# Will this change to a Trainium2 kernel pass its check?

The kernel runs 3 model parts in a row (ditxl, bertb, codegen350) on the 8 cores of one Trainium2 chip. It is written with Tile and Bass and kept as a source tree under src/, which a build step joins into one file. The check builds it, runs it in the instruction-level simulator with the race detector on, and compares the outputs with a reference. The source before the change passes.

## The change

~~~diff
--- a/src/bertb/config.py
+++ b/src/bertb/config.py
@@ -9,6 +9,4 @@
     return rank if rank < 6 else rank - 6
 B_V, B_O, G_A, B_A, B_DOWN, G_M, B_M, B_Q, B_K = 0, 6, 12, 18, 24, 30, 36, 42, 44
 C_GA, C_BA, C_UP, ROWS = 46, 54, 62, 66
-BROWS, WQKV, WO = 18, 20, 23
-WUP, WDN = (25, 26), (27, 28)
 
--- a/src/bertb/ff.py
+++ b/src/bertb/ff.py
@@ -1,7 +1,7 @@
 from src.common import exchange
 from src.common.kernel import ACT, ALU
 from src.common.norm_t import Norm, affine, center, copies, mean_pe, scaled, variance
-from src.common.stream import RING
+from src.common.stream import landed
 from src.bertb import config as c
 UP, OWN, OTHER, STATS = (4, 5, 6), (0, 4), (7, 5), (6, 7)
 PER = c.V // 3
@@ -21,8 +21,7 @@
         for i in range(PER):
             m = (PER * q + i) % c.HC
             pe.matmul(at(q, i), t.b_up[:], t.ident[: c.HC, m : m + 1].to_broadcast([c.HC, c.L]), start=i == 0, stop=False, skip_group_check=True)
-    for n in c.WUP:
-        pe.wait_ge(k.ring[n % RING], 16 * (n // RING + 1))
+    landed(k, pe, "b_wup")
     for q in range(3):
         for i in range(PER):
             v = PER * q + i
@@ -50,8 +49,7 @@
 def down(k):
     t, s, pe, act, dve = k.t, k.s, k.pe, k.act, k.dve
     half = lambda banks, a: k.bank(banks[a])[:, : 3 * c.L].rearrange("p (f l) -> p f l", l=c.L)
-    for n in c.WDN:
-        pe.wait_ge(k.ring[n % RING], 16 * (n // RING + 1))
+    landed(k, pe, "b_wdn")
     pe.wait_ge(s.up_act, 10)
     pe.wait_ge(s.bu_act, 1)
     for a in range(2):
--- a/src/bertb/load.py
+++ b/src/bertb/load.py
@@ -1,4 +1,4 @@
-from src.common.stream import issue, issue_by_rank
+from src.common.stream import cut, issue, issue_by_rank
 from src.bertb import config as c
 ROW_DMAS = 10
 def rows(k):
@@ -17,13 +17,10 @@
         at = slice(128 * c.pair(rank), 128 * c.pair(rank) + 128)
         small = [(t.b_rows[i : i + 2, :64], g("b_" + n)[at].rearrange("(h e) -> h e", e=64)) for i, n in ((c.B_Q, "q"), (c.B_K, "k"))]
         return small + [(t.b_wqkv[:, i], g("w_" + n)[:, at].rearrange("(k p) n -> p k n", p=128)) for i, n in enumerate("qkv")]
-    issue_by_rank(k, c.BROWS, 5, mine)
-    issue(k, c.WO, [(t.b_wo[:], g("w_o").rearrange("(k p) n -> p k n", p=128))])
-def ff(k, first, name, tile):
-    w, n = k.ins["bertb_" + name].rearrange("(k p) n -> p k n", p=128), tile.shape[1] // 2
-    issue(k, first, [(tile[:, n * i : n * i + n], w[:, n * i : n * i + n]) for i in range(2)])
+    issue_by_rank(k, "b_wqkv", 5, mine)
+    issue(k, "b_wo", *cut(t.b_wo, g("w_o").rearrange("(k p) n -> p k n", p=128)))
 def up(k):
-    ff(k, c.WUP[0], "w_up", k.t.b_wup)
+    issue(k, "b_wup", *cut(k.t.b_wup, k.ins["bertb_w_up"].rearrange("(k p) n -> p k n", p=128)))
 def down(k):
-    ff(k, c.WDN[0], "w_down", k.t.b_wdn)
+    issue(k, "b_wdn", *cut(k.t.b_wdn, k.ins["bertb_w_down"].rearrange("(k p) n -> p k n", p=128)))
 
--- a/src/bertb/oproj.py
+++ b/src/bertb/oproj.py
@@ -1,7 +1,7 @@
 from src.common import exchange
 from src.common.kernel import ALU, BF
 from src.common.norm_t import Norm, affine, center, copies, mean_pe, scaled, variance
-from src.common.stream import RING
+from src.common.stream import landed
 from src.bertb import config as c
 TURN, GROUP, STATS = 0, (4, 5), (6, 7)
 def residual(k):
@@ -21,7 +21,7 @@
     last.then_inc(s.bo_pe, 1)
     dve.wait_ge(s.bo_pe, 1)
     dve.tensor_tensor(t.b_mT[:], ps, t.b_cols[:, c.B_V : c.B_V + 6].unsqueeze(2).to_broadcast([128, c.KC, c.L]), ALU.add).then_inc(s.bo_dve, 1)
-    pe.wait_ge(k.ring[c.WO % RING], 16 * (c.WO // RING + 1))
+    landed(k, pe, "b_wo")
     pe.wait_ge(s.bo_dve, 2)
     for g in range(2):
         out = k.bank(GROUP[g])[:, : 3 * c.L]
--- a/src/bertb/qkv.py
+++ b/src/bertb/qkv.py
@@ -1,6 +1,6 @@
 from src.common import exchange
 from src.common.kernel import ACT, ALU, BF
-from src.common.stream import RING
+from src.common.stream import landed
 from src.bertb import config as c
 from src.bertb.load import ROW_DMAS
 BANKS = (0, 4, 5)
@@ -8,8 +8,7 @@
     t, s, pe = k.t, k.s, k.pe
     pe.wait_ge(s.own_dve, 2)
     pe.wait_ge(s.rows_b, 16 * ROW_DMAS)
-    for i in (c.BROWS, c.BROWS + 1):
-        pe.wait_ge(k.ring[i % RING], 16 * (i // RING + 1))
+    landed(k, pe, "b_wqkv")
     ps = k.bank(bank, dt=BF)[:, : c.ROWS]
     pe.transpose(ps, t.b_rows[:], t.ident[: c.ROWS, : c.ROWS]).then_inc(s.bc_pe, 1)
     k.dve.wait_ge(s.bc_pe, 1)
@@ -30,9 +29,6 @@
     exchange.gather(k, t.b_xa[:, :, f, :], t.d_y[:, 0, f, :], (s.x_hand0, s.x_hand1)[p], "R p k l -> S p R k l")
 def products(k):
     t, s, pe = k.t, k.s, k.pe
-    for i in range(3):
-        w = c.WQKV + i
-        pe.wait_ge(k.ring[w % RING], 16 * (w // RING + 1))
     pe.wait_ge(s.dn_dve, 9)
     for p in range(2):
         pe.wait_ge((s.x_hand0, s.x_hand1)[p], exchange.RECV)
--- a/src/codegen350/config.py
+++ b/src/codegen350/config.py
@@ -5,5 +5,4 @@
 EPS = 1e-5
 PIECE = 24
 GROUP = 8
-KEYS = (30, 31, 24, 29)
 
--- a/src/codegen350/ff.py
+++ b/src/codegen350/ff.py
@@ -1,12 +1,13 @@
 from src.common import exchange
 from src.common.kernel import ACT
 from src.codegen350 import config as c
+from src.codegen350.load import COUNTS
 HID, SHARE, SUM = 3, (4, 5), 6
 def up(k, first, last_chunk):
     t, s, pe = k.t, k.s, k.pe
     ps = k.bank(HID)[:, : 4 * c.B].rearrange("p (m b) -> p m b", m=4)
     if first == 0:
-        pe.wait_ge(s.late_u, 16)
+        pe.wait_ge(s.late_u, COUNTS["late_u"])
     for m in range(first, last_chunk):
         for j in range(c.KC):
             last = pe.matmul(ps[:, m, :], t.c_wup[:, j, 128 * m : 128 * m + 128], t.c_hT[:, j, :], start=j == 0, stop=j == c.KC - 1)
--- a/src/codegen350/keys.py
+++ b/src/codegen350/keys.py
@@ -1,5 +1,5 @@
 from src.common.kernel import BF
-from src.common.stream import RING
+from src.common.stream import landed
 from src.codegen350 import config as c
 GROUPS = c.B // c.GROUP
 def tile(k, b):
@@ -14,8 +14,7 @@
     first = c.GROUP * ORDER[r]
     v, i = tile(k, first)
     if i == 0:
-        n = c.KEYS[first // c.PIECE]
-        pe.wait_ge(k.ring[n % RING], 16 * (n // RING + 1))
+        landed(k, pe, f"c_k{first // c.PIECE}")
     ps = k.bank(bank, dt=BF)
     for b in range(c.GROUP):
         last = pe.transpose(ps[:, 128 * b : 128 * b + 128], v[:, i + b, :], k.t.ident[:])
--- a/src/codegen350/load.py
+++ b/src/codegen350/load.py
@@ -1,4 +1,4 @@
-from src.common.stream import issue
+from src.common.stream import cut, issue
 from src.codegen350 import config as c
 def rows(k):
     t, sp, g = k.t, k.sp, lambda n: k.ins["codegen350_" + n]
@@ -8,18 +8,20 @@
     src = k.ins["codegen350_" + name][c.PIECE * i : c.PIECE * (i + 1)]
     return tile[:], src.rearrange("b h (p two) e -> (h p) b (two e)", two=2)
 def keys(k, i):
-    issue(k, c.KEYS[i], [piece(k, "k_past", i, (k.t.c_k0, k.t.c_k1, k.t.c_k2, k.t.c_k3)[i])])
-COUNTS = {"late_f": 48, "late_v": 64}
+    issue(k, f"c_k{i}", piece(k, "k_past", i, (k.t.c_k0, k.t.c_k1, k.t.c_k2, k.t.c_k3)[i]))
+COUNTS = {"late_q": 48, "late_u": 32, "late_f": 16 * (4 + 8), "late_v": 64}
+def late(k, sem, dmas):
+    for dst, src in dmas:
+        k.sp.dma_start(dst, src).then_inc(sem, 16)
 def qkv(k):
-    for i, n in enumerate("qkv"):
-        k.sp.dma_start(k.t.c_wqkv[:, i], k.ins["codegen350_w_" + n].rearrange("(k p) n -> p k n", p=128)).then_inc(k.s.late_q, 16)
+    late(k, k.s.late_q, [(k.t.c_wqkv[:, i], k.ins["codegen350_w_" + n].rearrange("(k p) n -> p k n", p=128)) for i, n in enumerate("qkv")])
 def ff(k, i):
     dst, name = ((k.t.c_wup, "w_up"), (k.t.c_wdn, "w_down"))[i]
-    k.sp.dma_start(dst[:], k.ins["codegen350_" + name].rearrange("(k p) n -> p k n", p=128)).then_inc((k.s.late_u, k.s.late_f)[i], 16)
+    late(k, (k.s.late_u, k.s.late_f)[i], cut(dst, k.ins["codegen350_" + name].rearrange("(k p) n -> p k n", p=128)))
 def values(k, i):
-    k.sp.dma_start(*piece(k, "v_past", i, (k.t.c_v0, k.t.c_v1, k.t.c_v2, k.t.c_v3)[i])).then_inc(k.s.late_v, 16)
+    late(k, k.s.late_v, [piece(k, "v_past", i, (k.t.c_v0, k.t.c_v1, k.t.c_v2, k.t.c_v3)[i])])
 def out(k):
     src = k.ins["codegen350_w_o"].rearrange("(h e) n -> e h n", h=2)
     for i in range(2):
-        k.sp.dma_start(k.t.c_wo[64 * i : 64 * i + 64], src).then_inc(k.s.late_f, 16)
+        late(k, k.s.late_f, cut(k.t.c_wo[64 * i : 64 * i + 64], src))
 
--- a/src/codegen350/qkv.py
+++ b/src/codegen350/qkv.py
@@ -2,6 +2,7 @@
 from src.common.kernel import ALU
 from src.common.norm_t import Norm, affine, center, mean_pe, scaled, variance
 from src.codegen350 import config as c
+from src.codegen350.load import COUNTS
 BANKS = {"q": 4, "k": 6, "v": 7, "qr": 0, "kr": 6}
 STATS = (0, 4)
 def hand_over(k):
@@ -28,7 +29,7 @@
     for i, n in enumerate("qkv"):
         ps = k.bank(BANKS[n])[:, : c.B]
         if i == 0:
-            pe.wait_ge(s.late_q, 48)
+            pe.wait_ge(s.late_q, COUNTS["late_q"])
         for j in range(c.KC):
             if i == 0:
                 pe.wait_ge(s.cl_dve, 5 + j)
--- a/src/common/kernel.py
+++ b/src/common/kernel.py
@@ -13,6 +13,7 @@
         self.t = place_all(nc, plan)
         self.psum = psum
         self.ring = [getattr(self.s, n) for n in STREAM]
+        self.counts, self.landed = [0] * len(STREAM), {}
     def bank(self, b, n=1, dt=F32):
         v = self.psum[:, b * BANK : (b + n) * BANK]
         return v if dt == F32 else v.bitcast(dt)
--- a/src/common/stream.py
+++ b/src/common/stream.py
@@ -1,15 +1,26 @@
 RING = 8
 NAMES = [f"stream{i}" for i in range(RING)]
-def issue(k, first, loads):
-    for i, (dst, src) in enumerate(loads, first):
-        if i >= RING:
-            k.sp.wait_ge(k.ring[i % RING], 16 * (i // RING))
-        k.sp.dma_start(dst, src).then_inc(k.ring[i % RING], 16)
-def issue_by_rank(k, first, count, loads_of):
-    for i in range(first, first + count):
-        if i >= RING:
-            k.sp.wait_ge(k.ring[i % RING], 16 * (i // RING))
+PIECE = 256
+def cut(dst, src, n=PIECE):
+    return [(dst[:, :, a : a + n], src[:, :, a : a + n]) for a in range(0, dst.shape[2], n)]
+def begin(k, name, dmas):
+    i = len(k.landed)
+    sem, count = k.ring[i % RING], k.counts[i % RING]
+    if count:
+        k.sp.wait_ge(sem, count)
+    k.counts[i % RING] = count + 16 * dmas
+    k.landed[name] = sem, count + 16 * dmas
+    return sem
+def issue(k, name, *dmas):
+    sem = begin(k, name, len(dmas))
+    for dst, src in dmas:
+        k.sp.dma_start(dst, src).then_inc(sem, 16)
+def issue_by_rank(k, name, count, dmas_of):
+    sem = begin(k, name, count)
     for arm in k.sp.switch_core_id(n=128):
-        for i, (dst, src) in enumerate(loads_of(arm.logical % 8), first):
-            k.sp.dma_start(dst, src).then_inc(k.ring[i % RING], 16)
+        for dst, src in dmas_of(arm.logical % 8):
+            k.sp.dma_start(dst, src).then_inc(sem, 16)
+def landed(k, engine, *names):
+    for n in names:
+        engine.wait_ge(*k.landed[n])
 
--- a/src/ditxl/config.py
+++ b/src/ditxl/config.py
@@ -11,5 +11,4 @@
 AUG = 96
 M1, M2 = 18, 36
 B_MOD, B_O, B_DOWN, B_V, B_UP, B_Q, B_K, ROWS = 0, 36, 45, 54, 63, 68, 70, 72
-X, WM1, WK, WO, WM2, XO, WUP, WDN = (0, 1, 4, 5, 6, 7), 2, 8, 9, 11, 13, 15, 16
 
--- a/src/ditxl/down.py
+++ b/src/ditxl/down.py
@@ -1,6 +1,6 @@
 from src.common import exchange
 from src.common.kernel import ALU
-from src.common.stream import RING
+from src.common.stream import landed
 from src.ditxl import config as c
 BANKS = ((0, 4, 5), (2, 3, 1))
 SUM_BANKS = ((6, 7, 6), (1, 2, 1))
@@ -8,8 +8,7 @@
     t, s, pe, dve = k.t, k.s, k.pe, k.dve
     if first == 0:
         if u == 0:
-            for i in (c.WDN, c.WDN + 1):
-                pe.wait_ge(k.ring[i % RING], 16 * (i // RING + 1))
+            landed(k, pe, "d_wdn")
             pe.wait_ge(s.op1_act, 6)
         else:
             dve.wait_ge(s.sent_ff, 3 * exchange.SENT)
--- a/src/ditxl/load.py
+++ b/src/ditxl/load.py
@@ -1,4 +1,4 @@
-from src.common.stream import RING, issue, issue_by_rank
+from src.common.stream import cut, issue, issue_by_rank, landed
 from src.ditxl import config as c
 def early(k):
     t, act, g = k.t, k.act, lambda n: k.ins["ditxl_" + n]
@@ -7,8 +7,8 @@
     act.dma_start(t.d_cond[1:2, :16], g("cond")[:, 128:144]).then_inc(k.s.rows_m, 16)
     act.dma_start(t.d_rows1[:], g("b_mod")[0 : 2 * c.D].rearrange("(n p) -> n p", p=128)).then_inc(k.s.rows_1, 16)
 def short_rows(k):
-    t, g, x = k.t, lambda n: k.ins["ditxl_" + n].rearrange("(k p) n -> p k n", p=128), c.X[3]
-    k.act.wait_ge(k.ring[x % RING], 16 * (x // RING + 1))
+    t, g = k.t, lambda n: k.ins["ditxl_" + n].rearrange("(k p) n -> p k n", p=128)
+    landed(k, k.act, "d_x3")
     k.act.dma_start(t.d_wqkv[:, 0], g("w_q")).then_inc(k.s.w_q, 16)
 def late_rows(k):
     g = k.ins["ditxl_w_v"].rearrange("(k p) n -> p k n", p=128)
@@ -31,20 +31,25 @@
 def first(k):
     t, g = k.t, lambda n: k.ins["ditxl_" + n]
     x, wm, one = g("x").rearrange("(p j) d -> p j d", j=c.NT), g("w_mod"), 128 * c.M1
-    tile = lambda j: (t.d_x[:, j, :], x[:, j, :])
-    issue(k, c.X[0], [tile(0), tile(1), (t.d_wm1[:], wm[0:128, :one]), (t.d_wm1b[:], wm[128:144, :one]), tile(2), tile(3), tile(4), tile(5)])
+    tile = lambda j: issue(k, f"d_x{j}", (t.d_x[:, j, :], x[:, j, :]))
+    tile(0), tile(1)
+    issue(k, "d_wm1", (t.d_wm1[:], wm[0:128, :one]))
+    issue(k, "d_wm1b", (t.d_wm1b[:], wm[128:144, :one]))
+    for j in range(2, c.NT):
+        tile(j)
     k.sp.wait_ge(k.s.x_m1, 16)
-    issue(k, c.WK, [(t.d_wqkv[:, 1], g("w_k").rearrange("(k p) n -> p k n", p=128))])
+    issue(k, "d_wk", (t.d_wqkv[:, 1], g("w_k").rearrange("(k p) n -> p k n", p=128)))
 def second(k):
     t, g = k.t, lambda n: k.ins["ditxl_" + n]
     kp = lambda w: w.rearrange("(k p) n -> p k n", p=128)
-    wm, one, wo, wdn = g("w_mod"), 128 * c.M1, kp(g("w_o")), g("w_down")
+    wm, one, wdn = g("w_mod"), 128 * c.M1, kp(g("w_down")[0:512, :])
     xr = g("x").rearrange("(h r l) d -> r h l d", h=2, r=8)
-    issue(k, c.WO, [(t.d_wo[:, :5, :], wo[:, :5, :]), (t.d_wo[:, 5:, :], wo[:, 5:, :])])
+    issue(k, "d_wo", *cut(t.d_wo, kp(g("w_o")), 288))
     rows(k)
     k.sp.wait_ge(k.s.md_h, 6)
     k.sp.wait_ge(k.s.md_ha, 3)
-    issue(k, c.WM2, [(t.d_wm2[:], wm[0:128, one:]), (t.d_wm2b[:], wm[128:144, one:])])
-    issue_by_rank(k, c.XO, 2, lambda r: [(t.d_xo[c.L * h : c.L * (h + 1), :], xr[r, h]) for h in range(2)])
-    issue(k, c.WUP, [(t.d_wup[:], kp(g("w_up"))), (t.d_wdn[:, :4, :], kp(wdn[0:512, :])), (t.d_wdn[:64, 4, :], wdn[512:576, :])])
+    issue(k, "d_wm2", (t.d_wm2[:], wm[0:128, one:]), (t.d_wm2b[:], wm[128:144, one:]))
+    issue_by_rank(k, "d_xo", 2, lambda r: [(t.d_xo[c.L * h : c.L * (h + 1), :], xr[r, h]) for h in range(2)])
+    issue(k, "d_wup", *cut(t.d_wup, kp(g("w_up")), 288))
+    issue(k, "d_wdn", *cut(t.d_wdn[:, :4, :], wdn, 288), (t.d_wdn[:64, 4, :], g("w_down")[512:576, :]))
 
--- a/src/ditxl/mod.py
+++ b/src/ditxl/mod.py
@@ -1,7 +1,7 @@
 from src.common import exchange
 from src.common.kernel import ACT, ALU, BF
 from src.common.setup import IDENT
-from src.common.stream import RING
+from src.common.stream import landed
 from src.ditxl import config as c
 def cond(k, bank):
     t, s = k.t, k.s
@@ -22,13 +22,13 @@
     k.dve.scalar_tensor_tensor(t.d_silu[:], t.d_th[:], 1.0, t.d_half[:], ALU.add, ALU.mult).then_inc(s.md_dve, 1)
 def sums(k, ps, w, blocks, load):
     t, s, pe = k.t, k.s, k.pe
-    pe.wait_ge(k.ring[load % RING], 16 * (load // RING + 1))
+    landed(k, pe, load)
     pe.wait_ge(s.md_dve, 3)
     for b in blocks:
         pe.matmul(ps[:, b : b + 1], w[:, 128 * b : 128 * b + 128], t.d_silu[:, 0:1], start=b == 0, stop=False, skip_group_check=True)
 def rest(k, ps, w, n, load, mine, pe_at):
     t, s, pe, dve = k.t, k.s, k.pe, k.dve
-    pe.wait_ge(k.ring[load % RING], 16 * (load // RING + 1))
+    landed(k, pe, load)
     for b in range(n):
         last = pe.matmul(ps[:, b : b + 1], w[:, 128 * b : 128 * b + 128], t.d_silu[:16, 1:2], start=False, stop=True, skip_group_check=True)
     last.then_inc(s.md_pe, 1)
@@ -51,8 +51,8 @@
     last.then_inc(s.md_pe, 1)
 def first(k, bank):
     t, ps = k.t, k.bank(bank)
-    sums(k, ps, t.d_wm1, range(c.M1), c.WM1)
-    rest(k, ps, t.d_wm1b, c.M1, c.WM1 + 1, t.d_m1, 1)
+    sums(k, ps, t.d_wm1, range(c.M1), "d_wm1")
+    rest(k, ps, t.d_wm1b, c.M1, "d_wm1b", t.d_m1, 1)
     rows(k, ps, c.M1, t.d_m1, t.d_m1r, 1, 3)
     exchange.gather(k, t.d_m1a[:], t.d_m1r[:], k.s.x_m1, "R b f -> S b R f")
 def first_total(k, bank):
@@ -77,9 +77,9 @@
         else:
             dve.tensor_scalar(t.d_hT[:, j, :], t.d_xT[:, j, :], sc, sh, ALU.mult, ALU.add).then_inc(s.md_h, 1)
 def second_sums(k, bank):
-    sums(k, k.bank(bank), k.t.d_wm2, range(c.M2), c.WM2)
+    sums(k, k.bank(bank), k.t.d_wm2, range(c.M2), "d_wm2")
 def second_rest(k, bank):
-    rest(k, k.bank(bank), k.t.d_wm2b, c.M2, c.WM2 + 1, k.t.d_m2, 4)
+    rest(k, k.bank(bank), k.t.d_wm2b, c.M2, "d_wm2", k.t.d_m2, 4)
 def second_rows(k, bank):
     t = k.t
     rows(k, k.bank(bank), c.M2, t.d_m2, t.d_m2r, 4, 7)
--- a/src/ditxl/oproj.py
+++ b/src/ditxl/oproj.py
@@ -1,7 +1,7 @@
 from src.common import exchange
 from src.common.kernel import ALU, BF
 from src.common.norm_t import Norm, affine, center, copies, mean_pe, scaled, variance
-from src.common.stream import RING
+from src.common.stream import landed
 from src.ditxl import config as c
 TURN = (0, 4)
 GROUP = ((1, 2, 3), (5, 0, 4))
@@ -33,8 +33,7 @@
     if first == 0:
         pe.wait_ge(op_dve, 1)
         if u == 0:
-            for i in (c.WO, c.WO + 1):
-                pe.wait_ge(k.ring[i % RING], 16 * (i // RING + 1))
+            landed(k, pe, "d_wo")
     for g in range(first, last_group):
         out = k.bank(GROUP[u][g])
         for m in range(3):
--- a/src/ditxl/own.py
+++ b/src/ditxl/own.py
@@ -1,11 +1,10 @@
 from src.common.kernel import ALU, BF
-from src.common.stream import RING
+from src.common.stream import landed
 from src.ditxl import config as c
 def own_rows(k, bank):
     t, s, pe, dve = k.t, k.s, k.pe, k.dve
     pe.wait_ge(s.md_dve, 10)
-    for i in (c.XO, c.XO + 1):
-        pe.wait_ge(k.ring[i % RING], 16 * (i // RING + 1))
+    landed(k, pe, "d_xo")
     ps = k.bank(bank, dt=BF)[:, : c.KC * 2 * c.L].rearrange("p (f h l) -> p f h l", h=2, l=c.L)
     for f in range(c.KC):
         last = pe.transpose(ps[:, f].rearrange("p h l -> p (h l)"), t.d_xo[:, 128 * f : 128 * f + 128], t.ident[: 2 * c.L, : 2 * c.L])
--- a/src/ditxl/qkv.py
+++ b/src/ditxl/qkv.py
@@ -1,5 +1,5 @@
 from src.common.kernel import ACT, ALU
-from src.common.stream import RING
+from src.common.stream import landed
 from src.ditxl import config as c
 TILE_BANK = (6, 7, 0, 1, 2, 3)
 V_BANK = (4, 5)
@@ -16,7 +16,7 @@
 def tokens(k):
     t, s, pe = k.t, k.s, k.pe
     pe.wait_ge(s.w_q, 16)
-    pe.wait_ge(k.ring[c.WK % RING], 16 * (c.WK // RING + 1))
+    landed(k, pe, "d_wk")
     for j in range(c.KC):
         pe.wait_ge((s.md_h, s.md_h, s.md_ha)[j % 3], (2 * (j // 3) + 1, 2 * (j // 3) + 2, j // 3 + 1)[j % 3])
         for n in range(c.NT):
--- a/src/ditxl/stats.py
+++ b/src/ditxl/stats.py
@@ -1,11 +1,9 @@
 from src.common.kernel import ACT
 from src.common.setup import IDENT
-from src.common.stream import RING
-from src.ditxl import config as c
+from src.common.stream import landed
 def moments(k, j):
     t, s, dve = k.t, k.s, k.dve
-    i = c.X[j]
-    dve.wait_ge(k.ring[i % RING], 16 * (i // RING + 1))
+    landed(k, dve, f"d_x{j}")
     for b in range(3):
         dve.bn_stats(t.d_st[:, j, b, :], t.d_x[:, j, 384 * b : 384 * b + 384]).then_inc(s.sd_st, 1)
     dve.wait_ge(s.sd_st, 3 * j + 3)
--- a/src/ditxl/up.py
+++ b/src/ditxl/up.py
@@ -1,12 +1,12 @@
 from src.common import exchange
 from src.common.kernel import ACT
-from src.common.stream import RING
+from src.common.stream import landed
 from src.ditxl import config as c
 BANKS = (1, 2, 3, 6, 7)
 def up(k, p, first=0, last_hidden=5):
     t, s, pe = k.t, k.s, k.pe
     if p == 0 and first == 0:
-        pe.wait_ge(k.ring[c.WUP % RING], 16 * (c.WUP // RING + 1))
+        landed(k, pe, "d_wup")
     if first == 0:
         pe.wait_ge(getattr(s, f"x_h2_0{p}"), exchange.RECV)
     for m in range(first, last_hidden):
--- a/src/plan.py
+++ b/src/plan.py
@@ -22,10 +22,11 @@
 C_RECEIVED, received_end = c.received(EARLY_AT + 9216)
 MIDDLE, ROWS_AT = d.middle(MIDDLE_AT)
 ff_at = MIDDLE_AT + 20736
-V012, v_end = c.values(MIDDLE_AT, "upc", 0, 1, 2)
+K1, v_at = c.key(MIDDLE_AT, 1, "upc")
+V12, v_end = c.values(v_at, "upc", 1, 2)
 B_ROWS, over_wo_end = b.rows(v_end)
-B_OVER_UP, k1_at = b.over_up(ff_at)
-K1, k1_end = c.key(k1_at, 1, "bup")
+B_OVER_UP, v0_at = b.over_up(ff_at)
+V0, over_up_end = c.values(v0_at, "bup", 0)
 ROWS, FIRST_AT = d.rows(ROWS_AT)
 B_ACTS, acts_end = b.acts(ROWS_AT)
 C_WO, _ = c.wo(ROWS_AT)
@@ -34,10 +35,10 @@
 C_ACTS, c_acts_end = c.acts(FIRST_AT + 13824)
 K2, k3_at = c.key(k2_at, 2, "load")
 K3, end = c.key(k3_at, 3, "load")
-PLAN = CONST + D_COLS + B_COLS + C_CONSTS + EARLY + D_FF + B_FF + C_WDN + C_WUP + V3 + C_RECEIVED + MIDDLE + V012 + B_ROWS + B_OVER_UP
+PLAN = CONST + D_COLS + B_COLS + C_CONSTS + EARLY + D_FF + B_FF + C_WDN + C_WUP + V3 + C_RECEIVED + MIDDLE + V12 + B_ROWS + B_OVER_UP + V0
 PLAN += ROWS + B_ACTS + C_WO + B_FIRST + C_WQKV + C_ACTS + K0 + K1 + K2 + K3
 FREE = END - BASE - end
-assert received_end <= EARLY_AT + 2 * 6912 and k0_end <= MIDDLE_AT and over_wo_end <= ff_at and k1_end <= ff_at + 10368
+assert received_end <= EARLY_AT + 2 * 6912 and k0_end <= MIDDLE_AT and over_wo_end <= ff_at and over_up_end <= ff_at + 10368
 assert c_acts_end <= k2_at and acts_end <= FIRST_AT, (c_acts_end - k2_at, acts_end - FIRST_AT)
 assert FREE >= 0, FREE
 LOADED = {"late_f": {"c_wdn", "c_wo"}, "late_v": {"c_v0", "c_v1", "c_v2", "c_v3"}}
--- a/src/stream_order.py
+++ b/src/stream_order.py
@@ -12,21 +12,20 @@
     g.rows(k)
     wait(s.x_mix0, RECV)
     b.up(k)
+    wait(s.x_h2_02, RECV)
+    g.keys(k, 3)
     wait(s.x_hand1, RECV)
+    wait(s.at_pv, 2)
     b.down(k)
-    g.keys(k, 3)
+    g.keys(k, 0)
     wait(s.x_bmix, RECV)
-    g.keys(k, 0)
+    g.keys(k, 1)
     wait(s.bo_pe, 3)
     g.qkv(k)
-    wait(s.up_pe, 10)
-    g.keys(k, 1)
-    wait(s.op1_pe, 4)
-    g.values(k, 0)
+    g.ff(k, 0)
+    g.values(k, 1), g.values(k, 2)
     wait(s.x_hand_c, RECV)
-    g.ff(k, 0)
-    for i in range(1, 4):
-        g.values(k, i)
+    g.values(k, 3), g.values(k, 0)
     g.ff(k, 1), g.out(k)
     wait(s.late_v, 64)
 
~~~

## Review

The change rewrites the stream ring into named loads and moves key and value loads in memory and order. In the stream order values(0) was behind op1_pe 4 and keys(1) behind up_pe 10, and the change drops both waits. Which offsets does src/plan.py give the tiles K1, V012, B_OVER_UP and the rest?

~~~text
$ cat -n src/plan.py | sed -n '1,80p'
1	from concourse import mybir
2	from src.common.arena import BASE, END, run
3	from src.bertb import plan as b
4	from src.codegen350 import plan as c
5	from src.ditxl import plan as d
6	BF, F32 = mybir.dt.bfloat16, mybir.dt.float32
7	f, z = "load", "cout"
8	CONST, at = run(
9	    0,
10	    ("ident", [128, 128], BF, f, z), ("ones", [128, 128], BF, f, z), ("ident_f", [128, 128], F32, f, z), ("eps6", [128, 1], F32, f, z), ("eps5", [128, 1], F32, f, z),
11	)
12	D_COLS, at = d.columns(at)
13	B_COLS, at = b.columns(at)
14	C_CONSTS, EARLY_AT = c.consts(at)
15	EARLY, MIDDLE_AT = d.early(EARLY_AT)
16	D_FF, b_ff_at = d.ff(EARLY_AT)
17	B_FF, c_wup_at = b.ff(b_ff_at)
18	C_WDN, _ = c.wdn(b_ff_at)
19	C_WUP, k0_at = c.wup(c_wup_at)
20	K0, k0_end = c.key(k0_at, 0, "oproj")
21	V3, _ = c.values(EARLY_AT, "bqkv", 3)
22	C_RECEIVED, received_end = c.received(EARLY_AT + 9216)
23	MIDDLE, ROWS_AT = d.middle(MIDDLE_AT)
24	ff_at = MIDDLE_AT + 20736
25	V012, v_end = c.values(MIDDLE_AT, "upc", 0, 1, 2)
26	B_ROWS, over_wo_end = b.rows(v_end)
27	B_OVER_UP, k1_at = b.over_up(ff_at)
28	K1, k1_end = c.key(k1_at, 1, "bup")
29	ROWS, FIRST_AT = d.rows(ROWS_AT)
30	B_ACTS, acts_end = b.acts(ROWS_AT)
31	C_WO, _ = c.wo(ROWS_AT)
32	B_FIRST, k2_at = b.first(FIRST_AT)
33	C_WQKV, _ = c.wqkv(FIRST_AT)
34	C_ACTS, c_acts_end = c.acts(FIRST_AT + 13824)
35	K2, k3_at = c.key(k2_at, 2, "load")
36	K3, end = c.key(k3_at, 3, "load")
37	PLAN = CONST + D_COLS + B_COLS + C_CONSTS + EARLY + D_FF + B_FF + C_WDN + C_WUP + V3 + C_RECEIVED + MIDDLE + V012 + B_ROWS + B_OVER_UP
38	PLAN += ROWS + B_ACTS + C_WO + B_FIRST + C_WQKV + C_ACTS + K0 + K1 + K2 + K3
39	FREE = END - BASE - end
40	assert received_end <= EARLY_AT + 2 * 6912 and k0_end <= MIDDLE_AT and over_wo_end <= ff_at and k1_end <= ff_at + 10368
41	assert c_acts_end <= k2_at and acts_end <= FIRST_AT, (c_acts_end - k2_at, acts_end - FIRST_AT)
42	assert FREE >= 0, FREE
43	LOADED = {"late_f": {"c_wdn", "c_wo"}, "late_v": {"c_v0", "c_v1", "c_v2", "c_v3"}}
44	LATE = LOADED["late_f"] | LOADED["late_v"]
45	NEW = {"c_nmax", "c_mrow", "c_ps", "c_dd", "c_u", "c_mix", "c_part"}
46	SUM = {"c_part", "c_pr", "c_blk", "c_y", "ident"}
47	NOT_FIRST = {"c_sb", "c_hid"}
48	FIRST = {n for n, *_ in PLAN} - LATE - NEW - NOT_FIRST - SUM | {"ident"}
49	SCORES = NOT_FIRST | {"c_k0", "c_k1", "c_k2", "c_k3", "c_qbd", "c_hT", "c_wup", "c_nm", "b_cols", "ident", "d_pr1", "d_mod", "d_r", "d_y", "d_out"}
50	SECOND = NEW | LATE | {"c_sb", "c_nm", "c_p", "c_xm", "c_z", "c_v", "c_hid", "c_hrow", "c_fr", "c_bdn", "ones", "ident"}
~~~

src/plan.py lines 25 to 28 place V012 at MIDDLE_AT, then B_ROWS at v_end, and B_OVER_UP then K1 from ff_at; the phase strings are still unexplained. Which tiles, sizes and phases does src/ditxl/plan.py set for early, ff, middle and rows?

~~~text
$ cat -n src/ditxl/plan.py | sed -n '1,80p'
1	from concourse import mybir
2	from src.common.arena import run
3	from src.ditxl.config import D, E, KC, L, M1, M2, NT, ROWS, T
4	BF, F32 = mybir.dt.bfloat16, mybir.dt.float32
5	def columns(at):
6	    col = [128, KC]
7	    return run(
8	        at,
9	        ("d_rows", [ROWS, 128], BF, "load", "ln1"), ("d_cols", [128, ROWS], F32, "ln1", "cattn"), ("d_bm", [128, M2], F32, "ln1", "attn"),
10	        ("d_rows1", [M1, 128], BF, "load", "ln1"), ("d_b1", [128, M1], F32, "ln1", "ln1"), ("d_cond", [2, 128], BF, "load", "ln1"), ("d_cc", [128, 2], F32, "ln1", "ln1"),
11	        ("d_th", [128, 2], F32, "ln1", "ln1"), ("d_half", [128, 2], F32, "ln1", "ln1"), ("d_silu", [128, 2], BF, "ln1", "attn"),
12	        ("d_m1", [128, M1], F32, "ln1", "ln1"), ("d_m1r", [M1, 128], F32, "ln1", "ln1"),
13	        ("d_sh1", col, F32, "ln1", "qkv"), ("d_sc1", col, F32, "ln1", "qkv"),
14	        ("d_m2", [128, M2], F32, "qkv", "attn"), ("d_m2r", [M2, 128], F32, "qkv", "attn"),
15	        ("d_mod", [128, 4, KC], F32, "attn", "cattn"), ("d_mbo", col, F32, "attn", "oproj"), ("d_mbd", col, F32, "attn", "cattn"),
16	        ("d_st", [128, NT, 3, 6], F32, "ln1", "ln1"), ("d_mv", [128, NT, 2], F32, "ln1", "ln1"), ("d_rs", [128, NT], F32, "ln1", "ln1"),
17	        ("d_nmax", [128, 2 * NT], BF, "attn", "attn"), ("d_rec", [128, NT, 1], F32, "attn", "attn"),
18	    )
19	def early(at):
20	    x, at = run(at, ("d_x", [128, NT, D], BF, "load", "ln1"), ("d_xh", [128, 3, D], BF, "ln1", "ln1"))
21	    p, _ = run(x[0][3], ("d_pT", [128, 2, NT, T], BF, "attn", "attn"))
22	    qk, _ = run(x[0][3], ("d_qk", [128, NT, 288], BF, "qkv", "qkv"))
23	    xt, at = run(at, ("d_xT", [128, KC, T], BF, "ln1", "ln1"), ("d_wm1", [128, 128 * M1], BF, "load", "ln1"), ("d_wm1b", [16, 128 * M1], BF, "load", "ln1"))
24	    w, _ = run(xt[0][3], ("d_wm2", [128, 128 * M2], BF, "qkv", "attn"), ("d_wm2b", [16, 128 * M2], BF, "qkv", "attn"))
25	    rest, at = run(
26	        at,
27	        ("d_hT", [128, KC, T], BF, "ln1", "qkv"), ("d_wqkv", [128, 3, KC, 144], BF, "load", "qkv"),
28	        *((f"d_{n}T{h}", [128, T], BF, "load", "attn") for n in "qk" for h in range(2)), ("d_vA", [128, NT, 2, E + 1], BF, "load", "attn"),
29	    )
30	    return x + p + qk + xt + w + rest, at
31	def middle(at):
32	    return run(at, ("d_wo", [128, KC, D], BF, "load", "oproj"), ("d_wup", [128, KC, 576], BF, "load", "boproj"), ("d_wdn", [128, 5, D], BF, "load", "cqkv"))
33	def rows(at):
34	    ch, f = [128, 2, KC, L], "oproj"
35	    first, mid = run(
36	        at,
37	        ("d_mix", [128, NT, 144], BF, "attn", "attn"), ("d_mr", [L, 2, 8, 144], BF, "load", f), ("d_xo", [2 * L, D], BF, "load", f),
38	        ("d_xb", ch, F32, "attn", f), ("d_mT", ch, BF, f, f), ("d_rb", ch, BF, f, f), ("d_c", ch, BF, f, f),
39	        ("d_sq", ch, BF, f, f), ("d_rstd", [128, 2, L], F32, f, f), ("d_t", ch, BF, f, f),
40	    )
41	    blocks, _ = run(mid, ("d_m1a", [M1, 8, 128], F32, "load", "ln1"), ("d_m2a", [M2, 8, 128], F32, "load", "attn"))
42	    last, end = run(
43	        mid,
44	        ("d_h2", ch, BF, f, "upn"), ("d_out", [L, 2, D], BF, "upn", "cattn"), ("d_r", ch, F32, f, "cattn"), ("d_y", ch, BF, "dnc", "cattn"),
45	    )
46	    return first + blocks + last, end
47	def ff(at):
48	    every = [128, 8, KC, L]
49	    return run(
50	        at,
51	        ("d_h2a0", every, BF, "oproj", "upn"), ("d_pr0", every, BF, "oproj", "upn"), ("d_h2a1", every, BF, "oproj", "boproj"),
52	        ("d_hid", [128, 5, 384], BF, "upc", "cqkv"), ("d_part", every, BF, "dnc", "cattn"), ("d_pr1", every, BF, "oproj", "cattn"),
53	    )
~~~

The placement is still open for the other two networks. Which tiles, sizes and phases do the lines of src/codegen350/plan.py give to key, values, wup, wdn, wo and wqkv?

~~~text
$ cat -n src/codegen350/plan.py | sed -n '1,70p'
1	from concourse import mybir
2	from src.common.arena import run
3	from src.codegen350.config import B, D, KC, PIECE, XC
4	BF, F32 = mybir.dt.bfloat16, mybir.dt.float32
5	CACHE = [128, PIECE, 128]
6	def consts(at):
7	    f, z = "load", "cout"
8	    return run(
9	        at,
10	        ("c_rot", [128, 128], BF, f, z), ("c_rot4", [128, 4, 128], BF, f, z), ("c_swap", [128, 64, 2], BF, f, z), ("c_row", [1, 2, 128], F32, f, z), ("c_cs", [1, 2, 16], BF, f, z),
11	        ("c_one", [1, 1], F32, f, z), ("c_csc", [128, 2], F32, f, z), ("c_hrow", [1, 2, 128], BF, f, z),
12	        ("c_first", [128, 1], F32, f, z), ("c_fr", [1, B], BF, f, z), ("c_bdn", [1, D], BF, f, z),
13	    )
14	def key(at, i, first):
15	    return run(at, (f"c_k{i}", CACHE, BF, first, "cattn"))
16	def received(at):
17	    return run(at, ("c_ya", [128, 8, XC, 48], BF, "boproj", "cqkv"))
18	def values(at, first, *pieces):
19	    return run(at, *((f"c_v{i}", CACHE, BF, first, "cattn") for i in pieces))
20	def wo(at):
21	    return run(at, ("c_wo", [128, 2, D], BF, "battn", "cout"))
22	def wqkv(at):
23	    return run(at, ("c_wqkv", [128, 3, KC, 128], BF, "bup", "cqkv"))
24	def wup(at):
25	    return run(at, ("c_wup", [128, KC, 512], BF, "oproj", "cattn"))
26	def wdn(at):
27	    return run(at, ("c_wdn", [128, 4, D], BF, "bout", "cout"))
28	def acts(at):
29	    f, x, h = "bdn", [128, XC, B], [128, B]
30	    return run(
31	        at,
32	        ("c_x", x, BF, "bout", "cout"), ("c_c", x, BF, "cqkv", "cqkv"), ("c_sq", x, BF, "cqkv", "cqkv"), ("c_rstd", h, F32, "cqkv", "cqkv"),
33	        ("c_t", x, BF, "cqkv", "cqkv"), ("c_hT", [128, KC, B], BF, "cqkv", "cattn"),
34	        ("c_q", h, BF, "cqkv", "cattn"), ("c_k", h, BF, "cqkv", "cattn"), ("c_v", [64, 2, B], BF, "cqkv", "cattn"), ("c_qbd", [128, 4, B], BF, "cqkv", "cattn"),
35	        ("c_z", [64, 2, B], BF, "cqkv", "cattn"), ("c_sb", [128, 2, B], BF, "cattn", "cattn"), ("c_nm", [B, 2], F32, "cattn", "cattn"),
36	        ("c_nmax", [B, 2], BF, "cattn", "cattn"), ("c_mrow", [1, 2, B], BF, "cattn", "cattn"), ("c_p", [128, 4, B], BF, f, "cattn"),
37	        ("c_ps", [128, 2, B], F32, "cattn", "cattn"), ("c_dd", [128, 2, B], F32, "cattn", "cattn"), ("c_u", [64, 2, B], F32, "cattn", "cattn"), ("c_mix", [128, 2, B], BF, "cattn", "cout"),
38	        ("c_hid", [128, 4, B], BF, "cattn", "cout"), ("c_xm", x, BF, "cqkv", "cout"), ("c_part", [B, D], BF, "cout", "cout"),
39	        ("c_pr", [B, 8, 128], BF, "cqkv", "cout"), ("c_blk", [B, 128], BF, "cout", "cout"), ("c_y", [B, 8, 128], BF, "cqkv", "cout"),
40	    )
~~~

The placement is still open for bertb. Which tiles, sizes and phases do the lines of src/bertb/plan.py give to rows, over_up, first, ff and acts?

~~~text
$ cat -n src/bertb/plan.py | sed -n '1,70p'
1	from concourse import mybir
2	from src.common.arena import run
3	from src.bertb.config import D, E, HC, KC, L, NT, ROWS, T, V
4	BF, F32 = mybir.dt.bfloat16, mybir.dt.float32
5	def columns(at):
6	    return run(at, ("b_rows", [ROWS, 128], BF, "load", "qkv"), ("b_cols", [128, ROWS], F32, "qkv", "cout"), ("b_up", [HC, 128], BF, "load", "bup"))
7	def first(at):
8	    return run(
9	        at,
10	        ("b_wqkv", [128, 3, KC, 128], BF, "load", "bqkv"), ("b_wo", [128, KC, D], BF, "load", "boproj"), ("b_pT", [128, 2, NT, T], BF, "battn", "battn"),
11	        ("b_wup", [128, KC, 128 * HC], BF, "load", "bup"),
12	    )
13	def ff(at):
14	    return run(at, ("b_wdn", [128, HC, D], BF, "oproj", "bdn"))
15	def rows(at):
16	    return run(at, ("b_out", [L, D], BF, "bout", "bout"))
17	def over_up(at):
18	    return run(at, ("b_hid", [128, V, L], BF, "bup", "bdn"))
19	def acts(at):
20	    ch = [128, KC, L]
21	    return run(
22	        at,
23	        ("b_xa", [128, 8, KC, L], BF, "upc", "bqkv"),
24	        *((f"b_{n}{h}", [128, T], BF, "upc", "battn") for n in ("qT", "kT") for h in range(2)),
25	        ("b_vT", [128, T], BF, "bqkv", "bqkv"), ("b_vA", [128, NT, 2, E + 1], BF, "upc", "battn"),
26	        ("b_nmax", [128, 2 * NT], BF, "battn", "battn"), ("b_rec", [128, NT, 1], F32, "battn", "battn"),
27	        ("b_mix", [128, NT, 128], BF, "battn", "battn"), ("b_mr", [L, 8, 128], BF, "upc", "boproj"), ("b_mT", ch, BF, "boproj", "boproj"),
28	        ("b_xb", ch, F32, "bqkv", "bdn"), ("b_r", ch, F32, "boproj", "bdn"), ("b_rb", ch, BF, "boproj", "bdn"), ("b_c", ch, BF, "boproj", "bdn"),
29	        ("b_sq", ch, BF, "boproj", "bdn"), ("b_rstd", [128, L], F32, "boproj", "bdn"), ("b_t", ch, BF, "boproj", "bdn"),
30	        ("b_x1", ch, BF, "boproj", "bdn"), ("b_y", ch, BF, "bdn", "bout"),
31	        ("b_x1p", ch, BF, "boproj", "bdn"), ("b_sh", ch, BF, "bdn", "bdn"), ("b_shp", ch, BF, "boproj", "bdn"),
32	    )
~~~

The plans showed d_wo ending in oproj, d_wup in boproj, and c_k1 or c_v0 declared from the phase passed in. Hazards named: K1, V1 and V2 over d_wo; V0 over d_wup; ring counts and late counts; landed looked up before issue; the SP wait x_h2_02 blocking. The SP order is known from the diff, but not the emission order in Python, on which the new dictionary of landed loads depends. Which lines of src define or call stream?

~~~text
$ grep -rnE 'stream\(|stream_order|short_rows|d\.early|def kernel|RECV|SENT' src
src/ditxl/down.py:15:            dve.wait_ge(s.sent_ff, 3 * exchange.SENT)
src/ditxl/down.py:38:    pe.wait_ge(getattr(s, f"x_ff_{u}{p}"), exchange.RECV)
src/ditxl/mod.py:47:    pe.wait_ge(sem, exchange.RECV)
src/ditxl/up.py:11:        pe.wait_ge(getattr(s, f"x_h2_0{p}"), exchange.RECV)
src/ditxl/up.py:29:            pe.wait_ge(getattr(s, f"x_h2_1{p}"), exchange.RECV)
src/ditxl/load.py:9:def short_rows(k):
src/ditxl/oproj.py:22:    pe.wait_ge((s.x_mix0, s.x_mix1)[u], exchange.RECV)
src/ditxl/oproj.py:65:            k.pool.wait_ge(s.sent_h2, exchange.SENT * p)
src/schedule.py:9:from src import stream_order as stream
src/schedule.py:18:    load.short_rows(k)
src/schedule.py:25:    load.early(k)
src/schedule.py:88:    k.pool.wait_ge(k.s.x_hand_c, exchange.RECV)
src/schedule.py:149:        stream.stream(k)
src/schedule.py:173:        k.sp.wait_ge(s.x_out, exchange.RECV)
src/schedule.py:175:        k.pool.wait_ge(s.sent, 10 * exchange.SENT)
src/schedule.py:176:        k.pool.wait_ge(s.sent_h2, 6 * exchange.SENT)
src/schedule.py:177:        k.pool.wait_ge(s.sent_pair, 2 * exchange.SENT)
src/schedule.py:178:        k.pool.wait_ge(s.sent_ff, 6 * exchange.SENT)
src/common/exchange.py:2:RECV = 16
src/common/exchange.py:3:SENT = 16
src/common/exchange.py:13:        assert bin(mask).count("1") == RECV
src/plan.py:15:EARLY, MIDDLE_AT = d.early(EARLY_AT)
src/stream_order.py:3:from src.common.exchange import RECV
src/stream_order.py:5:def stream(k):
src/stream_order.py:13:    wait(s.x_mix0, RECV)
src/stream_order.py:15:    wait(s.x_hand1, RECV)
src/stream_order.py:18:    wait(s.x_bmix, RECV)
src/stream_order.py:26:    wait(s.x_hand_c, RECV)
src/bertb/ff.py:31:                pe.wait_ge(s.x_pair0, exchange.RECV)
src/bertb/ff.py:73:    dve.wait_ge(s.x_pair1, exchange.RECV)
src/bertb/qkv.py:38:        pe.wait_ge((s.x_hand0, s.x_hand1)[p], exchange.RECV)
src/bertb/oproj.py:18:    pe.wait_ge(s.x_bmix, exchange.RECV)
src/codegen350/ff.py:52:    pe.wait_ge(s.x_part, exchange.RECV)
src/codegen350/qkv.py:16:    k.dve.wait_ge(s.x_hand_c, exchange.RECV)
~~~

The grep pointed to src/schedule.py line 149 for the stream emission. In which order do the lines of src/schedule.py emit the work of each engine, and is load.short_rows emitted before or after stream.stream?

~~~text
$ cat -n src/schedule.py | sed -n '1,80p'
1	from concourse import mybir
2	from src.bertb import ff, qkv as bqkv
3	from src.bertb import heads as bheads
4	from src.bertb import oproj as boproj
5	from src.bertb import out as bout
6	from src.codegen350 import ff as cff
7	from src.codegen350 import keys, rot, scores
8	from src.codegen350 import qkv as cqkv
9	from src import stream_order as stream
10	from src.codegen350.load import COUNTS
11	from src.plan import FIRST, LOADED, SCORES, SECOND, SUM
12	from src.common import exchange, setup
13	from src.common.warm import warm
14	from src.ditxl import columns, down, heads, ln1, load, mod, oproj, out, own, qkv, up
15	BF, ACT = mybir.dt.bfloat16, mybir.ActivationFunctionType
16	def first_vectors(k):
17	    mod.silu(k)
18	    load.short_rows(k)
19	    columns.first_biases(k, 6)
20	    mod.first(k, 7)
21	    load.late_rows(k)
22	def start(k):
23	    k.act.preload_act_table_set("exp_and_others")
24	    setup.constants(k)
25	    load.early(k)
26	    qkv.fixed(k)
27	    mod.cond(k, 7)
28	    k.act.preload_act_table_set("natural_log_exp_and_others")
29	    ln1.ln1(k, lambda: first_vectors(k), lambda: mod.first_total(k, 7))
30	    mod.first_columns(k, 7)
31	    mod.apply_first(k)
32	def ditxl(k):
33	    heads.run(k)
34	    oproj.send_mix(k)
35	    mod.second_total(k, 4)
36	    own.own_rows(k, 4)
37	    bqkv.columns(k, 4)
38	    oproj.turn(k, 0), oproj.project(k, 0)
39	    oproj.turn(k, 1)
40	    oproj.ln2_start(k, 0)
41	    oproj.project(k, 1, 0, 1)
42	    oproj.ln2_end(k, 0), oproj.send_h2(k, 0)
43	    oproj.project(k, 1, 1)
44	    up.up(k, 0, 0, 2)
45	    oproj.ln2_start(k, 1)
46	    up.up(k, 0, 2)
47	    oproj.ln2_end(k, 1), oproj.send_h2(k, 1)
48	    k.act.preload_act_table(ACT.Gelu_apprx_tanh)
49	    up.up(k, 1), up.up(k, 2)
50	    bqkv.fixed(k)
51	    down.residual(k, 0)
52	    down.down(k, 0, 0, 3), down.send(k, 0, 0)
53	    down.down(k, 0, 3, 6), down.send(k, 0, 1)
54	    down.down(k, 0, 6, 7)
55	    down.total(k, 0, 0), bqkv.hand_over(k, 0)
56	    down.down(k, 0, 7, 8)
57	    down.total(k, 0, 1), bqkv.hand_over(k, 1)
58	    down.down(k, 0, 8, 9), down.send(k, 0, 2)
59	    rot.ranks(k), rot.masks(k), rot.rotation(k, 3)
60	    for m in range(2):
61	        up.late(k, m, m + 1), up.gelu(k, 1, m, m + 1)
62	    k.act.preload_act_table_set("natural_log_exp_and_others")
63	    k.pe.wait_ge(k.s.cr_dve, rot.COLUMNS)
64	def bertb(k):
65	    bqkv.products(k), bqkv.empty(k)
66	    bheads.run(k, lambda: (down.total(k, 0, 2), boproj.residual(k)), lambda: up.late(k, 2, 3, 0, 3), lambda: up.late(k, 2, 3, 3, 6), lambda: up.late(k, 2, 3, 6))
67	    boproj.send_mix(k, 8)
68	    k.pe.wait_ge(k.s.at_mix, 8)
69	    k.pe.wait_ge(k.s.up_act, 7)
70	    keys.turns(k, 0, (6, 7, 2))
71	    boproj.project(k)
72	    keys.turned(k, k.pe, 3)
73	    up.late(k, 3, 1, 0, 4)
74	    boproj.ln_start(k)
75	    up.late(k, 3, 1, 4)
76	    boproj.ln_end(k), ff.exchange_pair(k)
77	    up.late(k, 4, 0)
78	    k.act.preload_act_table(ACT.Gelu_apprx_tanh)
79	    up.gelu(k, 1, 2, 3), up.gelu(k, 1, 3, 1), up.gelu(k, 1, 4, 0)
80	    ff.up(k), ff.residual(k)
~~~

The rest of the emission order is still open. What do the later lines of src/schedule.py, with lines 88 and 149, do with the phases and counts?

~~~text
$ cat -n src/schedule.py | sed -n '81,160p'
81	    k.act.preload_act_table_set("natural_log_exp_and_others")
82	    ff.down(k)
83	    down.down(k, 1, 0, 1)
84	    ff.ln_start(k)
85	    down.down(k, 1, 1, 2)
86	    ff.ln_end(k), rot.zeros(k)
87	    cqkv.hand_over(k)
88	    k.pool.wait_ge(k.s.x_hand_c, exchange.RECV)
89	    down.down(k, 1, 2, 3), down.send(k, 1, 0)
90	    keys.turns(k, 3, (0, 4, 5))
91	    down.down(k, 1, 3, 5)
92	    k.pe.wait_ge(k.s.bd_act, 4)
93	    out.rows(k, 0)
94	    keys.turned(k, k.pe, 6)
95	    down.residual(k, 1)
96	def codegen350(k):
97	    cqkv.ln_start(k)
98	    down.down(k, 1, 5, 6), down.send(k, 1, 1)
99	    cqkv.ln_end(k)
100	    k.pe.wait_ge(k.s.cl_act, 2)
101	    k.pe.wait_ge(k.s.dn_dve, 15)
102	    keys.turns(k, 6, (5, 2, 3))
103	    k.pe.wait_ge(k.s.ro_act, 2)
104	    cqkv.products(k)
105	    keys.turned(k, k.pe, 8)
106	    keys.turns(k, 9, (5, 1))
107	    keys.turned(k, k.pe, 9)
108	    keys.turns(k, 11, (3,))
109	    down.down(k, 1, 6, 7)
110	    k.pe.wait_ge(k.s.cq_act, 2)
111	    bout.rows(k, 7)
112	    keys.turned(k, k.pe, 12)
113	    down.down(k, 1, 7, 9), down.send(k, 1, 2)
114	def codegen350_scores(k):
115	    k.act.preload_act_table(ACT.Gelu_apprx_tanh)
116	    k.pe.wait_ge(k.s.dn_dve, 17)
117	    cff.up(k, 0, 2)
118	    keys.turned(k, k.pe, 12)
119	    scores.scores(k)
120	    cff.up(k, 2, 4), cff.gelu(k)
121	    k.act.preload_act_table_set("natural_log_exp_and_others")
122	    k.pe.wait_ge(k.s.cq_dve, 4)
123	    for p in range(3):
124	        down.total(k, 1, p)
125	    out.rows(k, 1)
126	def codegen350_end(k):
127	    scores.maximum(k)
128	    scores.exps(k)
129	    cff.share_start(k)
130	    cff.share_down(k, 0)
131	    k.pe.wait_ge(k.s.ro_act, 4)
132	    scores.values(k)
133	    cff.share_down(k, 1)
134	    cff.share(k)
135	def program(k):
136	    tc, nc, s, t = k.tc, k.nc, k.s, k.t
137	    k.y0 = [nc.dram_tensor(f"y0_rows{u}", [384, 1152], BF) for u in range(2)]
138	    k.y1 = nc.dram_tensor("y1_rows", [384, 768], BF)
139	    def store(*pairs):
140	        for arm in tc.SwitchCoreId([mybir.EngineType.SP], n=128):
141	            if arm.logical % 8 == 0:
142	                for out, src in pairs:
143	                    nc.sync.dma_start(out, src)
144	    used = lambda names: [v[:] for n, v in vars(t).items() if n in names]
145	    first = {(s.enda, 1): used(FIRST) + [k.psum[:]], (s.got0, 1): [k.y0[0][:, :], k.y1[:, :]]}
146	    for n, tensors in LOADED.items():
147	        first[getattr(s, n), COUNTS[n]] = used(tensors)
148	    with tc.tile_critical(name="layers", done=first):
149	        stream.stream(k)
150	        start(k)
151	        ditxl(k)
152	        bertb(k)
153	        codegen350(k)
154	        k.dve.wait_ge(s.ck_act, 6)
155	        k.dve.wait_ge(s.cq_act, 2)
156	        k.dve.memset(t.c_nm[:], 0.0).then_inc(s.enda, 1)
157	        exchange.wait_rank0(k.sp, [s.x_y0_0], 1, s.sent0, s.own0)
158	        exchange.wait_rank0(k.sp, [s.x_y1_0], 1, s.sent1, s.own1)
159	        k.sp.nop().then_inc(s.got0, 1)
160	    store((k.outs[0][384:768, :], k.y0[0][:, :]), (k.outs[1][:, :], k.y1[:, :]))
~~~

src/schedule.py line 149 emits stream.stream before start, so landed names exist before line 18 runs, and lines 146 to 147 take COUNTS for Tile. The order of the o-projection on PE is known from src/schedule.py lines 38 to 43. Which increments of op1_pe and which waits before send_h2 do the lines of src/ditxl/oproj.py show, so that the last read of d_wo can be placed?

~~~text
$ cat -n src/ditxl/oproj.py | sed -n '1,80p'
1	from src.common import exchange
2	from src.common.kernel import ALU, BF
3	from src.common.norm_t import Norm, affine, center, copies, mean_pe, scaled, variance
4	from src.common.stream import RING
5	from src.ditxl import config as c
6	TURN = (0, 4)
7	GROUP = ((1, 2, 3), (5, 0, 4))
8	STATS = ((6, 7), (5, 0))
9	def send_mix(k):
10	    t, s = k.t, k.s
11	    k.pool.wait_ge(s.at_mix, 4)
12	    for u, h in enumerate(c.HALVES):
13	        exchange.scatter(k, t.d_mr[:, u], t.d_mix[64 * h : 64 * h + 64], (s.x_mix0, s.x_mix1)[u], "R (S a) j f -> S (a j) R f")
14	def sems(k, u):
15	    s = k.s
16	    return ((s.op0_pe, s.op0_dve, s.op0_act), (s.op1_pe, s.op1_dve, s.op1_act))[u]
17	def turn(k, u):
18	    t, s, pe, dve = k.t, k.s, k.pe, k.dve
19	    op_pe, op_dve, _ = sems(k, u)
20	    mr = t.d_mr[:, u].rearrange("p r f -> p (r f)")
21	    ps = k.bank(TURN[u], dt=BF)[:, : c.KC * c.L].rearrange("p (f l) -> p f l", l=c.L)
22	    pe.wait_ge((s.x_mix0, s.x_mix1)[u], exchange.RECV)
23	    if u == 0:
24	        pe.wait_ge(s.bc_dve, 1)
25	    for f in range(c.KC):
26	        last = pe.transpose(ps[:, f, :], mr[:, 128 * f : 128 * f + 128], t.ident[: c.L, : c.L])
27	    last.then_inc(op_pe, 1)
28	    dve.wait_ge(op_pe, 1)
29	    dve.tensor_tensor(t.d_mT[:, u], ps, t.d_cols[:, c.B_V : c.B_V + 9].unsqueeze(2).to_broadcast([128, c.KC, c.L]), ALU.add).then_inc(op_dve, 1)
30	def project(k, u, first=0, last_group=3):
31	    t, pe, dve = k.t, k.pe, k.dve
32	    op_pe, op_dve, _ = sems(k, u)
33	    if first == 0:
34	        pe.wait_ge(op_dve, 1)
35	        if u == 0:
36	            for i in (c.WO, c.WO + 1):
37	                pe.wait_ge(k.ring[i % RING], 16 * (i // RING + 1))
38	    for g in range(first, last_group):
39	        out = k.bank(GROUP[u][g])
40	        for m in range(3):
41	            f = 3 * g + m
42	            for j in range(c.KC):
43	                last = pe.matmul(out[:, c.L * m : c.L * m + c.L], t.d_wo[:, j, 128 * f : 128 * f + 128], t.d_mT[:, u, j, :], start=j == 0, stop=j == c.KC - 1)
44	        last.then_inc(op_pe, 1)
45	        dve.wait_ge(op_pe, 2 + g)
46	        for m in range(3):
47	            f = 3 * g + m
48	            last = dve.scalar_tensor_tensor(t.d_r[:, u, f, :], out[:, c.L * m : c.L * m + c.L], t.d_mod[:, 0, f : f + 1], t.d_xb[:, u, f, :], ALU.mult, ALU.add)
49	        last.then_inc(op_dve, 1)
50	def ln2(k, u):
51	    t = k.t
52	    base = {"pe": 4, "dve": 1, "act": 0}
53	    return Norm(t.d_r[:, u], t.d_rb[:, u], t.d_c[:, u], t.d_sq[:, u], t.d_rstd[:, u], t.d_t[:, u], t.eps6[:], c.D, STATS[u], sems(k, u), base)
54	def ln2_start(k, u):
55	    m = ln2(k, u)
56	    copies(k, m, 3), mean_pe(k, m, 3), center(k, m, 3)
57	def ln2_end(k, u):
58	    m, t = ln2(k, u), k.t
59	    variance(k, m, 3), scaled(k, m, 3), affine(k, m, 3, t.d_h2[:, u], t.d_mod[:, 2, :], t.d_mod[:, 1, :])
60	def send_h2(k, u):
61	    t, s = k.t, k.s
62	    for p in range(c.PIECES):
63	        k.pool.wait_ge(sems(k, u)[1], 6 + 3 * p + 3)
64	        if p and u == 0:
65	            k.pool.wait_ge(s.sent_h2, exchange.SENT * p)
66	        f = slice(3 * p, 3 * p + 3)
67	        exchange.gather(k, (t.d_h2a0, t.d_h2a1)[u][:, :, f, :], t.d_h2[:, u, f, :], getattr(s, f"x_h2_{u}{p}"), "R p k l -> S p R k l", sent=s.sent_h2)
~~~

The last reads of d_wup lie in the up and late work, still unread. Which PE steps read d_wup, and at which of them does up_pe come to 10 according to src/ditxl/up.py?

~~~text
$ cat -n src/ditxl/up.py | sed -n '1,50p'
1	from src.common import exchange
2	from src.common.kernel import ACT
3	from src.common.stream import RING
4	from src.ditxl import config as c
5	BANKS = (1, 2, 3, 6, 7)
6	def up(k, p, first=0, last_hidden=5):
7	    t, s, pe = k.t, k.s, k.pe
8	    if p == 0 and first == 0:
9	        pe.wait_ge(k.ring[c.WUP % RING], 16 * (c.WUP // RING + 1))
10	    if first == 0:
11	        pe.wait_ge(getattr(s, f"x_h2_0{p}"), exchange.RECV)
12	    for m in range(first, last_hidden):
13	        n = c.CHUNKS[m]
14	        for j in range(3 * p, 3 * p + 3):
15	            last = pe.matmul(k.bank(BANKS[m])[:n, :384], t.d_wup[:, j, 128 * m : 128 * m + n], t.d_h2a0[:, :, j, :], start=j == 0, stop=j == c.KC - 1)
16	        if p == c.PIECES - 1:
17	            last.then_inc(s.up_pe, 1)
18	    if p == c.PIECES - 1:
19	        for m in range(5):
20	            gelu(k, 0, m, BANKS[m])
21	def gelu(k, u, m, bank):
22	    t, s, act, n = k.t, k.s, k.act, c.CHUNKS[m]
23	    act.wait_ge(s.up_pe, 5 * u + m + 1)
24	    act.activation(t.d_hid[:n, m, :], k.bank(bank)[:n, :384], ACT.Gelu_apprx_tanh, bias=t.d_cols[:n, c.B_UP + m : c.B_UP + m + 1]).then_inc(s.up_act, 1)
25	def late(k, m, bank, first=0, last_chunk=c.KC):
26	    t, s, pe, n = k.t, k.s, k.pe, c.CHUNKS[m]
27	    if m == 0:
28	        for p in range(c.PIECES):
29	            pe.wait_ge(getattr(s, f"x_h2_1{p}"), exchange.RECV)
30	        k.act.wait_ge(s.dn_pe, 9)
31	    for j in range(first, last_chunk):
32	        last = pe.matmul(k.bank(bank)[:n, :384], t.d_wup[:, j, 128 * m : 128 * m + n], t.d_h2a1[:, :, j, :], start=j == 0, stop=j == c.KC - 1)
33	    if last_chunk == c.KC:
34	        last.then_inc(s.up_pe, 1)
~~~

The senders of x_bmix and the increments of bo_pe are still unread on the bertb side. Which steps precede the x_bmix send, and which reads of b_wo precede bo_pe 3 in src/bertb/oproj.py?

~~~text
$ cat -n src/bertb/oproj.py | sed -n '1,70p'
1	from src.common import exchange
2	from src.common.kernel import ALU, BF
3	from src.common.norm_t import Norm, affine, center, copies, mean_pe, scaled, variance
4	from src.common.stream import RING
5	from src.bertb import config as c
6	TURN, GROUP, STATS = 0, (4, 5), (6, 7)
7	def residual(k):
8	    t, s, dve = k.t, k.s, k.dve
9	    dve.wait_ge(s.rd_dve, 7)
10	    dve.wait_ge(s.bc_dve, 1)
11	    dve.tensor_tensor(t.b_xb[:], t.d_y[:, 0, : c.KC, :], t.b_cols[:, c.B_O : c.B_O + 6].unsqueeze(2).to_broadcast([128, c.KC, c.L]), ALU.add).then_inc(s.bo_dve, 1)
12	def send_mix(k, at_mix):
13	    k.pool.wait_ge(k.s.at_mix, at_mix)
14	    exchange.scatter(k, k.t.b_mr[:], k.t.b_mix[:], k.s.x_bmix, "R (S b) i f -> S (i b) R f")
15	def project(k):
16	    t, s, pe, dve = k.t, k.s, k.pe, k.dve
17	    ps = k.bank(TURN, dt=BF)[:, : c.KC * c.L].rearrange("p (f l) -> p f l", l=c.L)
18	    pe.wait_ge(s.x_bmix, exchange.RECV)
19	    for f in range(c.KC):
20	        last = pe.transpose(ps[:, f, :], t.b_mr[:, f, :], t.ident[: c.L, : c.L])
21	    last.then_inc(s.bo_pe, 1)
22	    dve.wait_ge(s.bo_pe, 1)
23	    dve.tensor_tensor(t.b_mT[:], ps, t.b_cols[:, c.B_V : c.B_V + 6].unsqueeze(2).to_broadcast([128, c.KC, c.L]), ALU.add).then_inc(s.bo_dve, 1)
24	    pe.wait_ge(k.ring[c.WO % RING], 16 * (c.WO // RING + 1))
25	    pe.wait_ge(s.bo_dve, 2)
26	    for g in range(2):
27	        out = k.bank(GROUP[g])[:, : 3 * c.L]
28	        for m in range(3):
29	            f = 3 * g + m
30	            for j in range(c.KC):
31	                last = pe.matmul(out[:, c.L * m : c.L * m + c.L], t.b_wo[:, j, 128 * f : 128 * f + 128], t.b_mT[:, j, :], start=j == 0, stop=j == c.KC - 1)
32	        last.then_inc(s.bo_pe, 1)
33	        dve.wait_ge(s.bo_pe, 2 + g)
34	        f = slice(3 * g, 3 * g + 3)
35	        dve.tensor_tensor(t.b_r[:, f, :], out.rearrange("p (f l) -> p f l", l=c.L), t.b_xb[:, f, :], ALU.add).then_inc(s.bo_dve, 1)
36	def ln(k):
37	    t, s = k.t, k.s
38	    return Norm(t.b_r[:], t.b_rb[:], t.b_c[:], t.b_sq[:], t.b_rstd[:], t.b_t[:], t.eps5[:], c.D, STATS, (s.bo_pe, s.bo_dve, s.bo_act), {"pe": 3, "dve": 2, "act": 0})
39	def ln_start(k):
40	    m = ln(k)
41	    copies(k, m, 2), mean_pe(k, m, 2), center(k, m, 2)
42	def ln_end(k):
43	    m, t = ln(k), k.t
44	    variance(k, m, 2), scaled(k, m, 2), affine(k, m, 2, t.b_x1[:], t.b_cols[:, c.G_A : c.G_A + 6], t.b_cols[:, c.B_A : c.B_A + 6])
~~~

Those lines showed that bo_pe 3 follows both groups that read b_wo, and that d_wo is read in project and d_wup in up and late on PE. The x_hand_c send decides whether c_v0 over d_wup is ordered after the last read of d_wup. Which waits stand ahead of that send in src/codegen350/qkv.py, and who waits for late_q?

~~~text
$ cat -n src/codegen350/qkv.py | sed -n '1,60p'
1	from src.common import exchange
2	from src.common.kernel import ALU
3	from src.common.norm_t import Norm, affine, center, mean_pe, scaled, variance
4	from src.codegen350 import config as c
5	BANKS = {"q": 4, "k": 6, "v": 7, "qr": 0, "kr": 6}
6	STATS = (0, 4)
7	def hand_over(k):
8	    k.pool.wait_ge(k.s.bd_dve, 11)
9	    exchange.gather(k, k.t.c_ya[:], k.t.b_y[:], k.s.x_hand_c, "R p k l -> S p R k l")
10	def ln(k):
11	    t, s = k.t, k.s
12	    base = {"pe": 0, "dve": 1, "act": -1}
13	    return Norm(t.c_x[:], t.c_x[:], t.c_c[:], t.c_sq[:], t.c_rstd[:], t.c_t[:], t.eps5[:], c.D, STATS, (s.cl_pe, s.cl_dve, s.cl_act), base, c.SUMS)
14	def ln_start(k):
15	    t, s, m = k.t, k.s, ln(k)
16	    k.dve.wait_ge(s.x_hand_c, exchange.RECV)
17	    for i in range(2):
18	        k.dve.tensor_copy(t.c_x[:, :, 48 * i : 48 * i + 48], t.c_ya[:, 6 + i, :, :]).then_inc(s.cl_dve, 1)
19	    k.pe.wait_ge(s.cl_dve, 2)
20	    mean_pe(k, m, 1), center(k, m, 1)
21	def ln_end(k):
22	    t, s, m = k.t, k.s, ln(k)
23	    variance(k, m, 1), scaled(k, m, 1)
24	    affine(k, m, 1, t.c_hT[:], t.b_cols[:, 46:54], t.b_cols[:, 54:62], [j % c.XC for j in range(c.KC)])
25	    k.dve.tensor_scalar(t.c_xm[:], t.c_x[:], t.c_first[:], None, ALU.mult).then_inc(s.cl_dve, 1)
26	def products(k):
27	    t, s, pe, dve, act = k.t, k.s, k.pe, k.dve, k.act
28	    for i, n in enumerate("qkv"):
29	        ps = k.bank(BANKS[n])[:, : c.B]
30	        if i == 0:
31	            pe.wait_ge(s.late_q, 48)
32	        for j in range(c.KC):
33	            if i == 0:
34	                pe.wait_ge(s.cl_dve, 5 + j)
35	            last = pe.matmul(ps, t.c_wqkv[:, i, j, :], t.c_hT[:, j, :], start=j == 0, stop=j == c.KC - 1)
36	        last.then_inc(s.cq_pe, 1)
37	    act.wait_ge(s.cq_pe, 3)
38	    for h in range(2):
39	        act.copy(t.c_v[:, h, :], k.bank(BANKS["v"])[64 * h : 64 * h + 64, : c.B]).then_inc(s.cq_act, 1)
40	    qr = k.bank(BANKS["qr"])[:, : 4 * c.B].rearrange("p (i b) -> p i b", i=4)
41	    kr = k.bank(BANKS["kr"])[:, : 2 * c.B].rearrange("p (h b) -> p h b", h=2)
42	    dve.wait_ge(s.cq_pe, 1)
43	    dve.tensor_copy(t.c_q[:], k.bank(BANKS["q"])[:, : c.B]).then_inc(s.cq_dve, 1)
44	    pe.wait_ge(s.cq_dve, 1)
45	    for i in range(4):
46	        last = pe.matmul(qr[:, i, :], t.c_rot4[:, i, :], t.c_q[:], start=True, stop=True)
47	    last.then_inc(s.cq_pe, 1)
48	    dve.wait_ge(s.cq_pe, 2)
49	    dve.tensor_copy(t.c_k[:], k.bank(BANKS["k"])[:, : c.B]).then_inc(s.cq_dve, 1)
50	    dve.wait_ge(s.cq_pe, 4)
51	    dve.tensor_copy(t.c_qbd[:], qr).then_inc(s.cq_dve, 1)
52	    pe.wait_ge(s.cq_dve, 2)
53	    for h in range(2):
54	        last = pe.matmul(kr[:, h, :], t.c_rot4[:, 2 * h, :], t.c_k[:], start=True, stop=True)
55	    last.then_inc(s.cq_pe, 1)
56	    dve.wait_ge(s.cq_pe, 5)
57	    dve.wait_ge(s.cq_dve, 3)
58	    own = t.c_qbd[:64].rearrange("p (h r) b -> p h r b", h=2)[:, :, 0, :]
59	    dve.tensor_mul(t.c_z[:], own, kr[:64]).then_inc(s.cq_dve, 1)
~~~

The last reads of b_hid, the neighbour of the moved c_v0, and the reads of b_wdn are still open. Which engines write and read b_hid and b_wdn in src/bertb/ff.py, and what orders them before the hand over?

~~~text
$ cat -n src/bertb/ff.py | sed -n '1,80p'
1	from src.common import exchange
2	from src.common.kernel import ACT, ALU
3	from src.common.norm_t import Norm, affine, center, copies, mean_pe, scaled, variance
4	from src.common.stream import RING
5	from src.bertb import config as c
6	UP, OWN, OTHER, STATS = (4, 5, 6), (0, 4), (7, 5), (6, 7)
7	PER = c.V // 3
8	FIRST = 4
9	def exchange_pair(k):
10	    t, s = k.t, k.s
11	    exchange.to_pair(k, [
12	        (t.b_x1p[:], t.b_x1[:], s.x_pair0, [(s.bo_dve, 12)]), (t.b_shp[:], t.b_sh[:], s.x_pair1, [(s.bs_dve, 1), (s.bu_act, 4)]),
13	    ])
14	def up(k):
15	    t, s, pe, act = k.t, k.s, k.pe, k.act
16	    pe.wait_ge(s.rows_u, 16)
17	    at = lambda q, i: k.bank(UP[q])[:, c.L * i : c.L * i + c.L]
18	    for q in range(3):
19	        if q == 2:
20	            pe.wait_ge(s.bo_dve, 5)
21	        for i in range(PER):
22	            m = (PER * q + i) % c.HC
23	            pe.matmul(at(q, i), t.b_up[:], t.ident[: c.HC, m : m + 1].to_broadcast([c.HC, c.L]), start=i == 0, stop=False, skip_group_check=True)
24	    for n in c.WUP:
25	        pe.wait_ge(k.ring[n % RING], 16 * (n // RING + 1))
26	    for q in range(3):
27	        for i in range(PER):
28	            v = PER * q + i
29	            m, x = v % c.HC, t.b_x1 if v < c.HC else t.b_x1p
30	            if v == c.HC:
31	                pe.wait_ge(s.x_pair0, exchange.RECV)
32	            for j in range(c.KC):
33	                if v == 0:
34	                    pe.wait_ge(s.bo_dve, 7 + j)
35	                last = pe.matmul(at(q, i), t.b_wup[:, j, 128 * m : 128 * m + 128], x[:, j, :], start=False, stop=j == c.KC - 1, skip_group_check=True)
36	        last.then_inc(s.bu_pe, 1)
37	        act.wait_ge(s.bu_pe, q + 1)
38	        act.activation(t.b_hid[:, PER * q : PER * q + PER, :], k.bank(UP[q])[:, : PER * c.L].rearrange("p (m l) -> p m l", l=c.L), ACT.Gelu_apprx_tanh).then_inc(s.bu_act, 1)
39	def residual(k):
40	    t, s, dve = k.t, k.s, k.dve
41	    dve.wait_ge(s.bo_dve, 12)
42	    dve.tensor_tensor(t.b_xb[:], t.b_x1[:], t.b_cols[:, c.B_DOWN : c.B_DOWN + 6].unsqueeze(2).to_broadcast([128, c.KC, c.L]), ALU.add).then_inc(s.bd_dve, 1)
43	def products(k, banks, tokens, chunks, a):
44	    t = k.t
45	    for f in range(3):
46	        out, at = k.bank(banks[a])[:, c.L * f : c.L * f + c.L], 128 * (3 * a + f)
47	        for m in chunks:
48	            last = k.pe.matmul(out, t.b_wdn[:, m, at : at + 128], t.b_hid[:, c.HC * tokens + m, :], start=m == 0 and f == 0, stop=m == c.HC - 1, skip_group_check=True)
49	    return last
50	def down(k):
51	    t, s, pe, act, dve = k.t, k.s, k.pe, k.act, k.dve
52	    half = lambda banks, a: k.bank(banks[a])[:, : 3 * c.L].rearrange("p (f l) -> p f l", l=c.L)
53	    for n in c.WDN:
54	        pe.wait_ge(k.ring[n % RING], 16 * (n // RING + 1))
55	    pe.wait_ge(s.up_act, 10)
56	    pe.wait_ge(s.bu_act, 1)
57	    for a in range(2):
58	        products(k, OWN, 0, range(FIRST), a)
59	    pe.wait_ge(s.bu_act, 3)
60	    for a in range(2):
61	        products(k, OTHER, 1, range(c.HC), a).then_inc(s.bd_pe, 1)
62	    dve.wait_ge(s.bd_pe, 1)
63	    dve.tensor_copy(t.b_sh[:, :3, :], half(OTHER, 0)).then_inc(s.bs_dve, 1)
64	    act.wait_ge(s.bd_pe, 2)
65	    act.copy(t.b_sh[:, 3:, :], half(OTHER, 1)).then_inc(s.bu_act, 1)
66	    for a in range(2):
67	        products(k, OWN, 0, range(FIRST, c.HC), a).then_inc(s.bd_pe, 1)
68	    dve.wait_ge(s.bd_dve, 1)
69	    for a in range(2):
70	        f = slice(3 * a, 3 * a + 3)
71	        dve.wait_ge(s.bd_pe, 3 + a)
72	        dve.tensor_tensor(t.b_r[:, f, :], half(OWN, a), t.b_xb[:, f, :], ALU.add).then_inc(s.bs_dve, 1)
73	    dve.wait_ge(s.x_pair1, exchange.RECV)
74	    for a in range(2):
75	        f = slice(3 * a, 3 * a + 3)
76	        dve.wait_ge(s.bs_dve, 2 + a)
77	        dve.tensor_tensor(t.b_r[:, f, :], t.b_r[:, f, :], t.b_shp[:, f, :], ALU.add).then_inc(s.bd_dve, 1)
78	def ln(k):
79	    t, s = k.t, k.s
80	    return Norm(t.b_r[:], t.b_rb[:], t.b_c[:], t.b_sq[:], t.b_rstd[:], t.b_t[:], t.eps5[:], c.D, STATS, (s.bd_pe, s.bd_dve, s.bd_act), {"pe": 4, "dve": 1, "act": 0})
~~~

In down, DVE waits for bd_pe before its increments of bd_dve, the hand-over's guard. Left weakly open is the sender's own part in a broadcast. Does the check on the changed kernel agree that the dropped op1_pe and up_pe waits are covered by x_bmix, bo_pe 3 and x_hand_c?

## Verdict

1. The change names stream loads, cuts large ones into several DMAs, swaps c_k1 with c_v0 in memory and drops the op1_pe 4 and up_pe 10 waits.
2. Ring: begin waits for the previous full count and landed for the new full count, so partial sums meet no wait. The stream is emitted (schedule.py 149) before any landed call.
3. late_f: 4 + 2 * 4 DMAs give 16 * 12, equal to COUNTS; late_u gets 2 * 16.
4. c_k1, c_v1, c_v2 and b_out over d_wo: 3 * 6144 + 1536 = 19968, below 20736. PE reads d_wo in project (schedule.py 38 to 43) before the bertb heads and boproj.project. The x_bmix send waits for at_mix 8; bo_pe 3 is later on PE.
5. c_v0 over d_wup, behind b_hid: 2304 + 6144 = 8448, below 10368. up.late(4) stands before ff.down on PE; the x_hand_c send waits for bd_dve 11, which follows bd_pe.
6. Deadlock: x_h2_02 precedes x_hand1 in the work.
7. Weightiest is step 5. Whether x_hand_c 16 includes the own send is likely yes, since c_ya is gathered over R. It is weighed as slightly open; passes.

Forecast: passes.

## The check

~~~text
tile_stack_ditxl_bertb_codegen350.py: 43 modules, 1895 lines
Relative error of output 0 in the simulator: 2.491e-03
Relative error of output 1 in the simulator: 5.730e-03
Relative error of output 2 in the simulator: 7.382e-03
1 passed
~~~

## What the pass rests on

The check answered that the changed kernel passes, so x_hand_c, bo_pe 3 and x_bmix cover the dropped waits in this run. The weightiest point was c_v0 over d_wup behind x_hand_c. With only the c_v0 load moved ahead of that wait, does the run still pass, or does it report the conflict with the reads in up.late?

The wait on x_hand_c in src/stream_order.py orders the load of c_v0 after the last PE reads of d_wup, whose bytes c_v0 now shares behind b_hid. Those reads are in up.late for m = 3 and m = 4, emitted after boproj.project (schedule.py lines 71 to 77), so bo_pe 3 does not cover them. With the load of c_v0 issued before x_hand_c, its DMA writes d_wup bytes while nothing orders it against those matmuls, and the race detector should report a race on them.

~~~diff
--- a/src/stream_order.py
+++ b/src/stream_order.py
@@ -23,9 +23,9 @@
     wait(s.bo_pe, 3)
     g.qkv(k)
     g.ff(k, 0)
-    g.values(k, 1), g.values(k, 2)
+    g.values(k, 1), g.values(k, 2), g.values(k, 0)
     wait(s.x_hand_c, RECV)
-    g.values(k, 3), g.values(k, 0)
+    g.values(k, 3)
     g.ff(k, 1), g.out(k)
     wait(s.late_v, 64)
 
~~~

Likely a data race: the build should succeed and the simulator's race detector should stop with a RaceCondition between the SP DMA write of c_v0 and a PE matmul read of d_wup in up.late.

~~~text
tile_stack_ditxl_bertb_codegen350.py: 43 modules, 1895 lines
E   concourse.bass_interp.WorkerRaceCondition: Worker process crashed during simulation: 1 (exit code 1), 2 (exit code 1), 3 (exit code 1), 4 (exit code 1), 5 (exit code 1), 6 (exit code 1), 7 (exit code 1), 8 (exit code 1)
E   Worker 1 raised bass_rust.RaceCondition: Single-core race (core 0)
E   WRITE(timed_kernel/c_v0_171) without proper synchronization with prior op READ(timed_kernel/d_wup_165) which is PE instruction #960, but this WRITE is only synchronized with PE instructions through #957. The current op is SDMA packets on HWDGE queue of SP (qSPDynamicHW) engines 0,1,2,3,4,5,6,7,8,9,10,11,12,13,14,15 (#74 on engine 0).
E   Prior Instruction I-3568 :  PE Matmult out=[dt.float32@banks_set+512:[[4096, 128], [1, 384]]] in=[dt.bfloat16@timed_kernel/d_h2a1_155_set+96:[[3456, 128], [432, 8], [1, 48]], dt.bfloat16@timed_kernel/d_wup_165_set+1536:[[5184, 128], [1, 128]]] start_tensor_calc=False stop_tensor_calc=False tile_size=(128, 128) tile_position=(0, 0)  layer=timed_kernel
E   Current Instruction I-1498 :  SP DMACopy out=[dt.bfloat16@timed_kernel/c_v0_171_set:[[3072, 128], [128, 24], [1, 128]]] in=[dt.bfloat16@codegen350_v_past_set:[[128, 128], [16384, 24], [1, 128]]] queue=qSPDynamicHW mode=Copy oob_is_err=True cce_op=AluOpType.bypass single_packet=False ant_dge_precooked=True  update:S[late_v]+=16 layer=timed_kernel
E   Prior READ AP: PhysicalAccessPattern(ap=[[5184, 128], [1, 128]], offset=1536, dtype=dt.bfloat16, dynamic_ap_info=None, memref='timed_kernel/d_wup_165', memsetref='timed_kernel/d_wup_165_set', shape_register=None, bass_ap=None)
E   Current WRITE AP: PhysicalAccessPattern(ap=[[3072, 128], [128, 24], [1, 128]], offset=0, dtype=dt.bfloat16, dynamic_ap_info=None, memref='timed_kernel/c_v0_171', memsetref='timed_kernel/c_v0_171_set', shape_register=None, bass_ap=None)
E   Shadow view of prior READ:1179
E   Shadow view of current WRITE:1899
E   Prior Instruction Traceback:
E     File "test_sim_stack_ditxl_bertb_codegen350.py", line 1161, in test_tile_stack_ditxl_bertb_codegen350
E       _rtest()
E     File "test_sim_stack_ditxl_bertb_codegen350.py", line 867, in test_tile_stack_ditxl_bertb_codegen350
E       _ret = tile_stack_ditxl_bertb_codegen350_kernel(tc, ins, outs)
E     File "src/main.py:28, in tile_stack_ditxl_bertb_codegen350_kernel
E       schedule__program(k)
E     File "src/schedule.py:152, in schedule__program
E       schedule__bertb(k)
E     File "src/schedule.py:73, in schedule__bertb
E       ditxl_up__late(k, 3, 1, 0, 4)
E     File "src/ditxl/up.py:32, in ditxl_up__late
E       last = pe.matmul(k.bank(bank)[:n, :384], t.d_wup[:, j, 128 * m : 128 * m + n], t.d_h2a1[:, :, j, :], start=j == 0, stop=j == ditxl_config__KC - 1)
E   Current Instruction Traceback:
E     File "test_sim_stack_ditxl_bertb_codegen350.py", line 1161, in test_tile_stack_ditxl_bertb_codegen350
E       _rtest()
E     File "test_sim_stack_ditxl_bertb_codegen350.py", line 867, in test_tile_stack_ditxl_bertb_codegen350
E       _ret = tile_stack_ditxl_bertb_codegen350_kernel(tc, ins, outs)
E     File "src/main.py:28, in tile_stack_ditxl_bertb_codegen350_kernel
E       schedule__program(k)
E     File "src/schedule.py:149, in schedule__program
E       stream_order__stream(k)
E     File "src/stream_order.py:26, in stream_order__stream
E       codegen350_load__values(k, 1), codegen350_load__values(k, 2), codegen350_load__values(k, 0)
E     File "src/codegen350/load.py:22, in codegen350_load__values
E       codegen350_load__late(k, k.s.late_v, [codegen350_load__piece(k, "v_past", i, (k.t.c_v0, k.t.c_v1, k.t.c_v2, k.t.c_v3)[i])])
E     File "src/codegen350/load.py:15, in codegen350_load__late
E       k.sp.dma_start(dst, src).then_inc(sem, 16)
E   caused by RuntimeError: in instruction I-1498: OpDebugInfo(OpDebugInfoData { op_name: None, tensorizer_id: None, filename: Some("tile_stack_ditxl_bertb_codegen350.py"), lineno: Some(327), bass_funcname: Some("codegen350_load__late"), kernel_name: Some("test_tile_stack_ditxl_bertb_codegen350:timed_kernel"), 
E   (The other workers' errors are in this exception's `raised`, and on stderr.)
1 failed
~~~

## Why

The change puts c_v0 on bytes of d_wup (src/plan.py), which PE reads in up.late for m = 3 and 4, after boproj.project. In src/stream_order.py the SP load of c_v0 stands behind x_hand_c. Pool sends that hand-over after bd_dve 11, which DVE reaches only after waiting for bd_pe, raised by PE work behind up.late. The changed kernel passed; with the c_v0 load ahead of x_hand_c, a RaceCondition named its write against the d_wup read of schedule.py line 73. The runs do not isolate the other moved loads, the ring counts or each sender's share in x_hand_c.

In these runs, a load over d_wup held behind a wait that follows the last up.late reads (up_pe 10 for c_k1 before, x_hand_c for c_v0 after), and raced with bo_pe 3 as its last wait.

Read before the verdict: src/plan.py:1-80, src/ditxl/plan.py:1-80, src/codegen350/plan.py:1-70, src/bertb/plan.py:1-70, src/schedule.py:1-80, src/schedule.py:81-160, src/ditxl/oproj.py:1-80, src/ditxl/up.py:1-50, src/bertb/oproj.py:1-70, src/codegen350/qkv.py:1-60, src/bertb/ff.py:1-80.
